# Will this change to a Trainium2 kernel pass its check?

The kernel runs 3 model parts in a row (pythia, gemma, granited) on the 8 cores of one Trainium2 chip. It is written with Tile and Bass and kept as a source tree under src/, which a build step joins into one file. The check builds it, runs it in the instruction-level simulator with the race detector on, and compares the outputs with a reference. The source before the change passes.

## The change

~~~diff
--- a/src/granited/layer.py
+++ b/src/granited/layer.py
@@ -28,7 +28,7 @@
         self.w.until((0, "gu2"))
         self.tables = Tables(self)
     def build_early(self):
-        self.w.until((0, "d3"))
+        self.w.until((0, "d0"))
 def pick_rows(L, by_column, scale, out):
     junk = L.small("junk", [128, 32], F32)
     L.nc.vector.scalar_tensor_tensor(
--- a/src/granited/loads.py
+++ b/src/granited/loads.py
@@ -3,7 +3,7 @@
 from src.common.weights import stacked
 from src.granited.config import LAYERS
 from src.granited.plan import PAGES, pages
-PACE = {(0, "k0"): 8, (0, "q1"): 5}
+PACE = {(0, "k0"): 8, (0, "d1"): 6, (1, "d2"): 5}
 def layer_loads(ins, l):
     k = ins["k_past"][l].rearrange("(i b) o (h s) e -> (b h) i (o s e)", i=2, h=8)
     v = ins["v_past"][l].rearrange("(w c) o (h s) e -> (c h) w (o s e)", c=2, h=64)
--- a/src/granited/stage_decoder.py
+++ b/src/granited/stage_decoder.py
@@ -11,11 +11,11 @@
 LN_EXP, TANH = "natural_log_exp_and_others", "exp_and_others"
 INPUT = (
     "D00 D01 X00 rope D02 D03 X01 D04 D05 X02 D06 D07 X03 keys0 keys1 keys2 keys3 O D10 S0 D11 N0 F0 "
-    "D12 D13 D14 D15 D16 r0a begin first signal after L3 X10 X11 X12"
+    "D12 D13 D14 D15 D16 r0a begin first signal after L6 X10 X11 X12"
 )
 ORDERS = (
     "kv q score Y0 r0b open0 L1 soft D17 X13 turn mix r0c L2 tanh D20 D21 X20 D30 D31 X30 D22 input out "
-    "r0d L3 S1 D23 X21 N1 F1 D32 D33 X31 gate_up silu r0e L6 D24 D25 D34 D35 D26 down X22 X32 ahead send "
+    "r0d L3 S1 D23 X21 N1 F1 D32 D33 X31 gate_up silu r0e D24 D25 D34 D35 D26 down signal after L6 X22 X32 ahead send "
     "D27 D36 D37 X23 X33 next0 next1 next2 next3",
     "r1a open1 L8 kv q score r1b L4 soft w4 turn mix r1c tanh S2 w2 Y1 N2 w8 out r1d L1 S3 w2 N3 w6 gate_up behind F2 silu "
     "r1e L6 w16 down ahead send E open2 next0 next1 next2 next3",
~~~

## Review

Start from the diff: the hunk in loads.py changes PACE, and the hunk in layer.py changes an until call. Question: where are PACE, until and build_early defined and used across src?

~~~text
$ grep -rnE 'PACE|until\(|build_early|\.pace|signal|"after|def after' src
src/pythia/stage_attention.py:29:    L.stream.follow("pythia", late_loads(L)).until("late")
src/schedule.py:33:    gemma.build_early()
src/schedule.py:47:    granited.build_early()
src/gemma/layer.py:27:        self.loads.until("gains")
src/gemma/layer.py:28:    def build_early(self):
src/gemma/stage_attention.py:46:    L.loads.until("gate_up0")
src/gemma/stage_up.py:61:    section = L.loads.until("gate_up1")
src/gemma/stage_up.py:63:    L.loads.until("gate_up2")
src/gemma/stage_up.py:64:    L.loads.until("w_down3")
src/common/stream.py:5:PACED = 8
src/common/stream.py:8:        self.key, self.moves, self.pace = key, moves, pace
src/common/stream.py:34:        self.count, self.paced, self.turn = {}, None, 0
src/common/stream.py:37:        if load.pace:
src/common/stream.py:38:            self.paced = self.paced or self.stream.take(PACED)
src/common/stream.py:44:            if load.pace:
src/common/stream.py:45:                lane = self.paced[self.turn % load.pace]
src/common/stream.py:47:            if load.pace and lane in self.count:
src/common/stream.py:58:        self.signals, self.given = None, 0
src/common/stream.py:59:    def issue(self, name, loads, signals=0):
src/common/stream.py:61:            if signals:
src/common/stream.py:62:                self.stream.nc.sync.wait_ge(self.signals, signals)
src/common/stream.py:67:    def until(self, key):
src/common/stream.py:72:    def burst(self, n, signals=0):
src/common/stream.py:74:        self.issue(f"burst{self.bursts}", [next(self.loads) for _ in range(n)], signals)
src/common/stream.py:75:    def signal(self, engine):
src/common/stream.py:76:        self.signals = self.signals or self.stream.tc.alloc_semaphore(f"{self.owner}_signals")
src/common/stream.py:77:        engine.nop().then_inc(self.signals, 1)
src/common/exchange.py:87:        for signal in self.cc.barrier_signals:
src/common/exchange.py:88:            no_dep(self.exchange.tc, reader.ins, signal, "the arrival comes after the entry barrier")
src/common/program.py:39:    def build_early(self):
src/granited/layer.py:15:        self.w.signal(self.nc.gpsimd)
src/granited/layer.py:28:        self.w.until((0, "gu2"))
src/granited/layer.py:30:    def build_early(self):
src/granited/layer.py:31:        self.w.until((0, "d3"))
src/granited/loads.py:6:PACE = {(0, "k0"): 8, (0, "q1"): 5}
src/granited/loads.py:36:            pace = PACE.get((l, key)) or pace
src/granited/stage_decoder.py:14:    "D12 D13 D14 D15 D16 r0a begin first signal after L3 X10 X11 X12"
src/granited/stage_decoder.py:51:            **stages, **beside, "L": lambda n: L.w.burst(n), "after": lambda: L.w.burst(0, L.w.given),
src/granited/stage_decoder.py:52:            "behind": lambda: behind_arrival(L), "signal": lambda: L.w.signal(L.nc.tensor),
~~~

The grep placed PACE in src/granited/loads.py, until, burst and signal in src/common/stream.py lines 59-77, and build_early in src/granited/layer.py, src/gemma/layer.py, src/common/program.py and src/schedule.py. Question: how do issue, pace, burst and signal place and order the loads?

~~~text
$ cat -n src/common/stream.py | sed -n '1,80p'
1	from collections import deque
2	from contextlib import contextmanager
3	from src.common.order import behind
4	LANES = 16
5	PACED = 8
6	class Load:
7	    def __init__(self, key, tiles, moves, pace=0):
8	        self.key, self.moves, self.pace = key, moves, pace
9	        self.tiles = tiles if isinstance(tiles, list) else [tiles]
10	class Stream:
11	    def __init__(self, tc):
12	        self.tc, self.nc = tc, tc.nc
13	        self.ring = deque(tc.alloc_semaphore(f"lane{n}") for n in range(LANES))
14	        self.seen = []
15	    def take(self, n):
16	        lanes = [self.ring[i] for i in range(n)]
17	        self.ring.rotate(-n)
18	        return lanes
19	    @contextmanager
20	    def section(self, name):
21	        done = {}
22	        with self.tc.tile_critical(name=name, done=done) as section:
23	            yield Section(self, done, section)
24	        self.seen.append(section)
25	    def follow(self, owner, loads):
26	        return LoadList(self, owner, loads)
27	    def load(self, queue, out, in_):
28	        self.seen.append(queue.dma_start(out=out, in_=in_).ins)
29	    def hold_section(self, section, inst, why):
30	        behind(self.tc, section, inst.ins, why)
31	class Section:
32	    def __init__(self, stream, done, critical):
33	        self.stream, self.done, self.critical = stream, done, critical
34	        self.count, self.paced, self.turn = {}, None, 0
35	    def issue(self, load):
36	        sp, last = self.stream.nc.sync, {}
37	        if load.pace:
38	            self.paced = self.paced or self.stream.take(PACED)
39	        else:
40	            (lane,) = self.stream.take(1)
41	            if lane in self.count:
42	                sp.wait_ge(lane, self.count[lane])
43	        for out, in_ in load.moves:
44	            if load.pace:
45	                lane = self.paced[self.turn % load.pace]
46	                self.turn += 1
47	            if load.pace and lane in self.count:
48	                sp.wait_ge(lane, self.count[lane])
49	            sp.dma_start(out=out, in_=in_).then_inc(lane, 16)
50	            self.count[lane] = last[lane] = self.count.get(lane, 0) + 16
51	        for lane, count in last.items():
52	            self.done.setdefault((lane, count), []).extend(load.tiles)
53	        return last
54	class LoadList:
55	    def __init__(self, stream, owner, loads):
56	        self.stream, self.owner, self.loads = stream, owner, iter(loads)
57	        self.tiles, self.bursts = {}, 0
58	        self.signals, self.given = None, 0
59	    def issue(self, name, loads, signals=0):
60	        with self.stream.section(f"{self.owner}_{name}") as section:
61	            if signals:
62	                self.stream.nc.sync.wait_ge(self.signals, signals)
63	            for load in loads:
64	                section.issue(load)
65	        self.tiles.update((load.key, load.tiles[0]) for load in loads)
66	        return section.critical
67	    def until(self, key):
68	        loads = []
69	        while not loads or loads[-1].key != key:
70	            loads.append(next(self.loads))
71	        return self.issue(key if isinstance(key, str) else "_".join(map(str, key)), loads)
72	    def burst(self, n, signals=0):
73	        self.bursts += 1
74	        self.issue(f"burst{self.bursts}", [next(self.loads) for _ in range(n)], signals)
75	    def signal(self, engine):
76	        self.signals = self.signals or self.stream.tc.alloc_semaphore(f"{self.owner}_signals")
77	        engine.nop().then_inc(self.signals, 1)
78	        self.given += 1
79	    def __getitem__(self, key):
80	        return self.tiles[key]
~~~

The first grep named src/granited/loads.py line 36 as the reader of PACE. Question: what pace does each of the granited loads get?

~~~text
$ cat -n src/granited/loads.py | sed -n '1,60p'
1	from src.common.names import BF16, P
2	from src.common.stream import Load
3	from src.common.weights import stacked
4	from src.granited.config import LAYERS
5	from src.granited.plan import PAGES, pages
6	PACE = {(0, "k0"): 8, (0, "q1"): 5}
7	def layer_loads(ins, l):
8	    k = ins["k_past"][l].rearrange("(i b) o (h s) e -> (b h) i (o s e)", i=2, h=8)
9	    v = ins["v_past"][l].rearrange("(w c) o (h s) e -> (c h) w (o s e)", c=2, h=64)
10	    o = stacked(ins["w_o"][l])
11	    rows = {n: ins[n][l].rearrange("(q m) n -> q (m n)", q=128) for n in ("w_k", "w_v", "w_q", "w_gate", "w_up", "w_down")}
12	    one = lambda src: ((2048,), [((slice(None),), src)])
13	    two = lambda a, b: ((2, a.shape[1]), [((0,), a), ((1,), b)])
14	    slots = lambda src: ((8, 256), [((s,), src[:, s]) for s in (slice(0, 4), slice(4, 8))])
15	    cut = lambda n, width=2048: slice(width * n, width * (n + 1))
16	    loads = {"kv": two(rows["w_k"], rows["w_v"])}
17	    loads.update((f"k{n}", one(k[:, n])) for n in range(2))
18	    loads.update((f"q{n}", one(rows["w_q"][:, cut(n)])) for n in range(2))
19	    loads.update((f"d{n}", one(rows["w_down"][:, cut(n)])) for n in range(4))
20	    loads.update((f"gu{n}", two(*(rows[w][:, cut(n)] for w in ("w_gate", "w_up")))) for n in range(4))
21	    for key, src in (("v", v), ("o", o)):
22	        loads.update((f"{key}{n}", slots(src[:, cut(n, 8)])) for n in range(2))
23	    return loads
24	def short_runs(moves):
25	    for out, in_ in moves:
26	        if len(out.shape) > 2:
27	            yield out, in_
28	            continue
29	        out, in_ = (ap.rearrange("p (x y c) -> p y x c", y=2, c=256) for ap in (out, in_))
30	        yield from ((out[:, y], in_[:, y]) for y in range(2))
31	def all_loads(L):
32	    loads = [layer_loads(L.ins, l) for l in range(LAYERS)]
33	    pace = None
34	    for stage in PAGES:
35	        for l, key, _ in pages(stage):
36	            pace = PACE.get((l, key)) or pace
37	            shape, moves = loads[l][key]
38	            t = L.place(f"{key}_{l}", [P, *shape], BF16)
39	            moves = [(t[(slice(None), *where)], src) for where, src in moves]
40	            yield Load((l, key), t, moves if stage == "g_up" else list(short_runs(moves)), pace)
~~~

The first grep showed a signal from gpsimd at src/granited/layer.py line 15, beside the tensor signal in stage_decoder.py line 52. Question: what surrounds that gpsimd signal, and what stands around the changed until call?

~~~text
$ cat -n src/granited/layer.py | sed -n '1,45p'
1	from src.common.exchange import GATHER
2	from src.common.names import ALU, CORES, F32, P
3	from src.common.program import Layer
4	from src.granited.loads import all_loads
5	from src.granited.plan import WINDOWS
6	from src.granited.tables import Tables
7	class Granited(Layer):
8	    def __init__(self, program):
9	        super().__init__(program, "granited", WINDOWS)
10	    def psum(self):
11	        return self.ring("products", [P, 512], F32)
12	    def gather(self, name, src, key=None, pattern=GATHER, **sizes):
13	        window = next(w for w, spec in WINDOWS.items() if name in spec.buffers)
14	        getattr(self, window).gather(self.t[name][:], src, pattern, key, **sizes)
15	        self.w.signal(self.nc.gpsimd)
16	        return self.t[name]
17	    def gather_rows(self, name, src, key):
18	        return self.gather(name, src, key, "R (i m) f -> S (R i) m f", m=CORES)
19	    def source(self, tag, shape, dtype, align=32):
20	        self.exchange.settle_key(tag)
21	        return self.small(tag, shape, dtype, align=align)
22	    def weight(self, l, tag, slot):
23	        tile, n = self.w[l, f"{tag}{slot // 8}"], slot % 8
24	        return tile[:, n] if tag in ("v", "o") else tile[:, 256 * n : 256 * (n + 1)]
25	    def load_early(self):
26	        self.program.rank_on("gpsimd")
27	        self.w = self.stream.follow("granited", all_loads(self))
28	        self.w.until((0, "gu2"))
29	        self.tables = Tables(self)
30	    def build_early(self):
31	        self.w.until((0, "d3"))
32	def pick_rows(L, by_column, scale, out):
33	    junk = L.small("junk", [128, 32], F32)
34	    L.nc.vector.scalar_tensor_tensor(
35	        junk[:], by_column, scale, L.tables.stack32, op0=ALU.mult, op1=ALU.mult, accum_out=out
36	    )
~~~

The first grep showed the after and signal words mapped at src/granited/stage_decoder.py lines 51-52, and the diff adds a second pair of them to ORDERS. Question: how are the words of INPUT and ORDERS run, and with which counts?

~~~text
$ cat -n src/granited/stage_decoder.py | sed -n '1,80p'
1	from src.common.handover import Output
2	from src.common.names import BF16
3	from src.common.order import behind, run_script, see_all
4	from src.common.pe import copy_in_turn, transposes
5	from src.gemma import stage_down as down
6	from src.granited.attend import mix, scores, softmax, turn
7	from src.granited.config import B, LAYERS
8	from src.granited.mlp import down_proj, gate_up, gather_hid, out_proj
9	from src.granited.project import alloc_keys, prep_keys, project_kv, project_q
10	from src.granited.residual import Residual, first_x
11	LN_EXP, TANH = "natural_log_exp_and_others", "exp_and_others"
12	INPUT = (
13	    "D00 D01 X00 rope D02 D03 X01 D04 D05 X02 D06 D07 X03 keys0 keys1 keys2 keys3 O D10 S0 D11 N0 F0 "
14	    "D12 D13 D14 D15 D16 r0a begin first signal after L3 X10 X11 X12"
15	)
16	ORDERS = (
17	    "kv q score Y0 r0b open0 L1 soft D17 X13 turn mix r0c L2 tanh D20 D21 X20 D30 D31 X30 D22 input out "
18	    "r0d L3 S1 D23 X21 N1 F1 D32 D33 X31 gate_up silu r0e L6 D24 D25 D34 D35 D26 down X22 X32 ahead send "
19	    "D27 D36 D37 X23 X33 next0 next1 next2 next3",
20	    "r1a open1 L8 kv q score r1b L4 soft w4 turn mix r1c tanh S2 w2 Y1 N2 w8 out r1d L1 S3 w2 N3 w6 gate_up behind F2 silu "
21	    "r1e L6 w16 down ahead send E open2 next0 next1 next2 next3",
22	    "r2a kv behind F3 q score r2b soft w4 turn mix tanh w16 r2c out Y2 w10 r2d gate_up silu w10 r2e after Y3 down",
23	)
24	def begin(L, y):
25	    L.tables.take_x(y)
26	    L.residual = Residual(L)
27	def behind_arrival(L):
28	    behind(L.tc, L.nc.gpsimd.nop().ins, L.arrived.ins, "leave the DMA engines to the gather")
29	def open_window(L, n, before):
30	    if n == 0:
31	        L.open_window("gathers0", *down.place_others(before))
32	        before.end[2] = before.end[3] = L.gathers0
33	    elif n == 1:
34	        L.open_window("gathers1")
35	    else:
36	        L.open_window("gathers2", down.place_last(before))
37	        before.end[4] = L.gathers2
38	def out(L, l):
39	    L.x = L.residual.send(f"xm{l}", out_proj(L, l))[:]
40	def send(L, l):
41	    L.x = L.residual.send(f"xa{l + 1}", L.y)[:]
42	def ahead(L):
43	    alloc_keys(L)
44	    L.nc.scalar.preload_act_table_set(LN_EXP)
45	def run(L, before, beside):
46	    L.nc.scalar.preload_act_table_set(LN_EXP)
47	    alloc_keys(L)
48	    for l, order in enumerate((INPUT + " " + ORDERS[0], *ORDERS[1:])):
49	        stages = {f"r{l}{part}": (lambda stage: lambda: L.arena.enter(stage))(f"r{l}{part}") for part in "abcde"}
50	        run_script(order, {
51	            **stages, **beside, "L": lambda n: L.w.burst(n), "after": lambda: L.w.burst(0, L.w.given),
52	            "behind": lambda: behind_arrival(L), "signal": lambda: L.w.signal(L.nc.tensor),
53	            "w": lambda *digits: L.consts.warm_up(L.bank("warming"), int("".join(map(str, digits)))),
54	            "begin": lambda: begin(L, before.y), "open": lambda n: open_window(L, n, before),
55	            "keys": lambda n: prep_keys(L, l, n), "next": lambda n: prep_keys(L, l + 1, n),
56	            "rope": lambda: L.tables.rope(L.psum()), "first": lambda: first_x(L),
57	            "kv": lambda: project_kv(L, l), "q": lambda: project_q(L, l), "score": lambda: scores(L, l),
58	            "soft": lambda: softmax(L, l), "turn": lambda: turn(L, l), "mix": lambda: mix(L, l),
59	            "tanh": lambda: L.nc.scalar.preload_act_table_set(TANH), "input": lambda: L.residual.load(L.tables.x_own),
60	            "out": lambda: out(L, l), "gate_up": lambda: gate_up(L, l), "silu": lambda: gather_hid(L, l), "ahead": lambda: ahead(L),
61	            "down": lambda: down_proj(L, l), "send": lambda: send(L, l),
62	        }, nc=L.nc)
63	    see_all(L.tc, L.nc.sync, [*L.stream.seen, *L.exchange.seen])
64	    finish(L, L.residual.last(L.y))
65	def finish(L, res):
66	    nc = L.nc
67	    o = L.small("osb", [B, 128, 2], BF16)
68	    for t in range(2):
69	        ps = L.ring("products", [B, 128], BF16)
70	        transposes(nc, [(ps[:], res[:, 32 * t : 32 * t + 32])], L.ident[:])
71	        copy_in_turn(nc, t + 1)(o[:, :, t], ps[:])
72	    y = Output(L, L.gather("last", o[:].rearrange("b q t -> b (q t)"), "o"))
73	    y.store(slice(None), y.tile[:].rearrange("b r n -> b (r n)"), by_all=True, queue=nc.scalar)
74	    L.exchange.settle()
~~~

These lines showed that every until or burst call is one critical section on nc.sync, that after waits for all signals given by gpsimd gathers and by nc.tensor, and that pace carries on. The load order was not shown. src/granited/loads.py line 5 imports pages from plan. Question: which keys lie between d0 and d3, and which bytes does each page occupy at which stage?

~~~text
$ cat -n src/granited/plan.py | sed -n '1,80p'
1	from src.common.arena import area, banks
2	from src.common.exchange import Spec
3	from src.common.names import CORES, P
4	from src.granited.config import B
5	AREAS = {
6	    "gathered0": area(77.5, 5, "r0b", "r1a"),
7	    "gathered1": area(12, 5, "r1a", "r2a"),
8	    "gathered2": area(114.75, 8, "r1e", "r2e"),
9	    "table32": area(151.5, 0.75, "g_up", "r2e"),
10	    "consts": area(72, 5, "g_up", "r2e"),
11	    "kt": area(135.5, 8.25, "g_down", "r2a"),
12	    "small": area(31.5, 9, "r0a", "r2e"),
13	    "products": banks(4, 4, "g_up", "r2e"),
14	    "keys": banks(4, 4, "g_down", "r2e"),
15	    "warming": banks(0, 1, "r1a", "r2e"),
16	}
17	PAGES = {
18	    "g_up": {0: "k0 58.5 k1 54 kv 63 q0 67.5 v0 147.5 v1 20.5 o0 161.5 o1 165.5 gu0 174.5 gu1 182.5 gu2 190.5"},
19	    "g_down": {0: "q1 77.5 gu3 87 d0 95 d1 99 d2 127.5 d3 131.5", 1: "k0 40.5 k1 44.5 kv 48.5"},
20	    "r0b": {1: "q0 54"},
21	    "r0c": {1: "q1 147.5 v0 20.5"},
22	    "r0d": {1: "v1 161.5 o0 165.5 o1 0"},
23	    "r0e": {1: "gu0 4 gu1 174.5 gu2 182.5 gu3 190.5 d0 87 d1 91"},
24	    "r1a": {1: "d2 95 d3 99", 2: "k0 127.5 k1 131.5 kv 40.5 q0 44.5 q1 104.5 v0 108.5"},
25	    "r1b": {2: "v1 48.5 o0 54 o1 147.5 gu0 152.5"},
26	    "r1d": {2: "gu1 161.5"},
27	    "r1e": {2: "gu2 174.5 gu3 182.5 d0 77.5 d1 20.5 d2 0 d3 4"},
28	}
29	LAST_USE = {"kv": "a", "q": "a", "v": "b", "o": "c", "gu": "d", "d": "e"}
30	def pages(stage):
31	    for l, words in PAGES[stage].items():
32	        words = words.split()
33	        yield from ((l, key, float(at)) for key, at in zip(words[::2], words[1::2]))
34	for stage in PAGES:
35	    for l, key, at in pages(stage):
36	        tag = key.rstrip("0123456789")
37	        last = (f"r{l - 1}e" if l else "g_down") if tag == "k" else f"r{l}{LAST_USE[tag]}"
38	        AREAS[f"{key}_{l}"] = area(at, 8 if tag == "gu" else 4, stage, last)
39	WINDOWS = {}
40	for n, names in enumerate(("mix0 xm0 hid0 xa1", "mix1 xm1 hid1 xa2", "mix2 xm2 hid2")):
41	    found = {name: (f"gathered{n}", [P, CORES, 4 * B if name.startswith("hid") else 2 * B]) for name in names.split()}
42	    if n == 2:
43	        found["last"] = ("gathered2", [B, CORES, 256])
44	    WINDOWS[f"gathers{n}"] = Spec(found, len(found) + (8, 0, 1)[n], counted=True)
~~~

Hazard named from stream.py lines 72-78 and layer.py line 15: a gpsimd signal of a later gather may meet the count that the new tensor signal should complete. The send word leads to src/granited/residual.py. Question: which work on nc.tensor stands between the new signal and the gather of send?

~~~text
$ cat -n src/granited/residual.py | sed -n '1,80p'
1	from src.common.arena import DMA_ALIGN
2	from src.common.names import ACTF, ALU, BF16, F32
3	from src.common.pe import accumulate, product
4	from src.granited.config import B
5	class Residual:
6	    def __init__(self, L):
7	        self.L = L
8	    def _add_half(self, out, y):
9	        self.L.nc.vector.scalar_tensor_tensor(out, y, 0.5, self.x[:], op0=ALU.mult, op1=ALU.add)
10	    def load(self, xs):
11	        L = self.L
12	        ps = L.psum()
13	        for t in range(2):
14	            product(L.nc, ps[:, 32 * t : 32 * t + 32], xs[:, t::2], L.ident[0:B, 0:B])
15	        self.x = L.small("resid", [128, 64], F32, bufs=2)
16	        L.nc.vector.tensor_copy(self.x[:], ps[:, 0:64])
17	    def send(self, name, y):
18	        L = self.L
19	        pay = L.source("pay", [128, 64], BF16, DMA_ALIGN)
20	        self._add_half(pay[:], y)
21	        got = L.gather_rows(name, pay[:], "pay")
22	        x = L.small("resid", [128, 64], F32, bufs=2)
23	        self._add_half(x[:], y)
24	        self.x = x
25	        return got
26	    def last(self, y):
27	        out = self.L.small("lastx", [128, 64], BF16)
28	        self._add_half(out[:], y)
29	        return out
30	def take(L, x, which, l):
31	    nc, xg, sq = L.nc, L.small("xg", [128, 16, B], BF16), L.small("sq", [128, 16, B], BF16)
32	    gain = L.tables.gains[:, which, l, :].unsqueeze(2).to_broadcast([128, 16, B])
33	    for half in (slice(0, 8), slice(8, 16)):
34	        nc.vector.tensor_tensor(xg[:, half], x[:, half], gain[:, half], op=ALU.mult)
35	    nc.scalar.activation(sq[:], x, ACTF.Square)
36	    L.xg, L.sq = xg, sq
37	def sum_squares(L):
38	    ss = L.psum()[:, 0:B]
39	    accumulate(L.nc, ss, [(L.consts.ones[:], L.sq[:, j]) for j in range(16)])
40	    return ss
41	def first_x(L):
42	    ps = L.psum()
43	    for j in range(16):
44	        product(L.nc, ps[:, B * j : B * j + B], L.tables.x_all[:, j::16], L.ident[0:B, 0:B])
45	    take(L, ps[:].rearrange("p (j b) -> p j b", b=B), 0, 0)
~~~

The same hazard depends on what down leaves on nc.tensor and in L.y, and stage_decoder.py line 8 takes down_proj and gather_hid from src/granited/mlp.py. Question: where do the last products of down_proj and the gather of gather_hid stand relative to the new signal?

~~~text
$ cat -n src/granited/mlp.py | sed -n '1,80p'
1	from src.common.arena import DMA_ALIGN
2	from src.common.names import ACTF, ALU, BF16, F32
3	from src.common.norms import half_inverse_root_dve
4	from src.common.pe import accumulate, grouped
5	from src.granited.config import B, D, EPS
6	from src.granited.layer import pick_rows
7	from src.granited.residual import sum_squares, take
8	def out_proj(L, l):
9	    y, mix = L.psum(), L.mix
10	    for t in range(2):
11	        accumulate(L.nc, y[:, 32 * t : 32 * t + 32], [
12	            (L.weight(l, "o", j)[:, t::2], mix[:, j // 2, 32 * (j % 2) : 32 * (j % 2) + 32]) for j in range(16)
13	        ])
14	    return y[:, 0:64]
15	def gate_up(L, l):
16	    nc = L.nc
17	    take(L, L.x.rearrange("p m (t b) -> p (m t) b", b=B), 1, l)
18	    gu = L.gu = L.psum()
19	    st = L.small("stm", [128, 8], F32)
20	    columns = lambda i, j: L.w[l, f"gu{i // 4}"][:, :, 512 * (i % 4) + 128 * j : 512 * (i % 4) + 128 * j + 128]
21	    for i in grouped(nc, gu[:, 0:256], 16, lambda i, j: (L.xg[:, i], columns(i, j))):
22	        if i == 0:
23	            L.arrived = nc.tensor.nop()
24	        if i == 6:
25	            pick_rows(L, sum_squares(L), 1.0 / D, st[:, 0:1])
26	            L.rh, L.rr = half_inverse_root_dve(nc, st, EPS)
27	def gather_hid(L, l):
28	    nc, gu = L.nc, L.gu
29	    th = L.small("th", [128, 128], F32)
30	    nc.scalar.activation(th[:], gu[:, 0:128], ACTF.Tanh, scale=L.rh)
31	    ga = L.small("ga", [128, 128], F32)
32	    nc.vector.scalar_tensor_tensor(ga[:], th[:], 1.0, gu[:, 0:128], op0=ALU.add, op1=ALU.mult)
33	    hid = L.small("hid", [128, 128], BF16)
34	    nc.vector.scalar_tensor_tensor(hid[:], ga[:], L.rr, gu[:, 128:256], op0=ALU.mult, op1=ALU.mult)
35	    ht = L.source("ht", [128, 128], BF16, DMA_ALIGN)
36	    nc.vector.transpose(ht[:], hid[:].rearrange("p (f t) -> p t f", t=4))
37	    L.hid = L.gather_rows(f"hid{l}", ht[:], "ht")
38	def down_proj(L, l):
39	    hid, y = L.hid, L.psum()
40	    for t in range(2):
41	        if t:
42	            L.arrived = L.nc.tensor.nop()
43	        accumulate(L.nc, y[:, B * t : B * t + B], [
44	            (
45	                L.weight(l, "d", j)[:, t::2],
46	                hid[:, j // 4, B * (j % 4) : B * (j % 4) + B],
47	            )
48	            for j in range(32)
49	        ])
50	    L.y = y[:, 0:64]
~~~

The plan showed d0 to d3 adjacent in order before layer 1, so three pages move; send showed vector work and a gather after down_proj, no nc.tensor work. The words X22 and X32 stand between them in ORDERS. Question: where in src are the D and X words defined?

~~~text
$ grep -rnE '"X"|"D"|def (own|exchange|send|part|fold|place_)|gpsimd|beside|run_script' src
src/pythia/norm.py:8:    on_gpsimd = i == 1
src/pythia/norm.py:9:    if on_gpsimd:
src/pythia/norm.py:15:        if not on_gpsimd:
src/pythia/stage_out.py:28:        nc.gpsimd.tensor_tensor(out=bias[:], in0=bs[:, 0, :], in1=bs[:, 1, :], op=ALU.add)
src/pythia/stage_out.py:30:            nc.gpsimd.tensor_tensor(out=xbs[:, t, :], in0=xs[:, t, :], in1=bias[:], op=ALU.add)
src/pythia/tables.py:17:    pool, mask, ones64 = L.nc.gpsimd, L.mask, L.ones64
src/pythia/stage_attention.py:2:from src.common.order import run_script
src/pythia/stage_attention.py:26:    run_script(BESIDE_QKV, {**TABLE, "n": mlp_norm}, L, bulk=qkv_woven(L))
src/pythia/stage_attention.py:31:    run_script(BESIDE_UP, TABLE, L, bulk=up_woven(L))
src/pythia/stage_norm.py:2:from src.common.order import run_script
src/pythia/stage_norm.py:51:        norm.attention_norm(L, k, 1, 2, L.nc.gpsimd if k in (3, 5, 7) else None)
src/pythia/stage_norm.py:83:    run_script(ORDER, {
src/pythia/stage_norm.py:87:        "pool": lambda: [norm.attention_norm(L, k, 0, 1, L.nc.gpsimd) for k in range(4, 8)],
src/schedule.py:48:    decoder.run(granited, gemma, beside=gemma_down.words(gemma))
src/gemma/layer.py:10:        self.rotary, self.beside = [], ""
src/gemma/layer.py:20:        return self.ring("acc" + self.beside, shape, F32)
src/gemma/layer.py:22:        return self.ring("turned" + self.beside, shape, dtype)
src/gemma/layer.py:24:        return self.ring("short" + self.beside, shape, F32)
src/gemma/tables.py:7:    L.nc.gpsimd.memset(L.mask[:], 0.0)
src/gemma/tables.py:22:    L.nc.gpsimd.tensor_scalar(L.gains[:], L.gains_raw[:], 1.0, None, ALU.add)
src/gemma/plan.py:51:    "acc_beside": banks(0, 2, "g_down", "r2b"),
src/gemma/plan.py:52:    "turned_beside": banks(2, 1, "g_down", "r2b"),
src/gemma/plan.py:53:    "short_beside": banks(3, 1, "g_down", "r2b"),
src/gemma/stage_attention.py:2:from src.common.order import run_script
src/gemma/stage_attention.py:47:    run_script(STEPS, TABLE, L, nc=L.nc)
src/gemma/stage_down.py:17:def exchange_piece(L, c, n):
src/gemma/stage_down.py:48:    L.beside, L.pieces, L.end = "_beside", 0, {}
src/gemma/stage_down.py:58:def place_others(L):
src/gemma/stage_down.py:60:def place_last(L):
src/gemma/stage_down.py:65:        "D": step(project_down), "X": step(exchange_piece), "S": step(sum_rows), "N": step(row_norm),
src/common/handover.py:13:    def own_rows(self, window, out, c, width):
src/common/handover.py:18:    def own_columns(self, out, rows, width):
src/common/handover.py:19:        at = bass.ds(self.program.rank_on("gpsimd") * width, width)
src/common/handover.py:20:        self.program.stream.load(self.nc.gpsimd, out, rows[:, at])
src/common/order.py:3:def run_script(script, table, *args, bulk=iter(()), nc=None):
src/common/rows.py:13:        nc.gpsimd.tensor_copy(ident32[:], ident[:])
src/common/rows.py:23:        nc.gpsimd.memset(self.select[:], 0.0)
src/common/rows.py:25:            nc.gpsimd.tensor_copy(self.select[:, b, ROWS * b : ROWS * (b + 1)], first[:])
src/common/rows.py:34:    def send_to_root(self, window, out, mine):
src/common/consts.py:14:        nc.gpsimd.memset(self.ident[:], 0.0)
(57 lines in all)
~~~

The count that matters: one tensor signal in INPUT, then gathers mix0, xm0, hid0, then the new tensor signal, so the wait is likely for 5, and xa1 also gives one. stage_decoder.py line 5 names src/gemma/stage_down.py. Question: do X22 and X32 put nc.tensor work ahead of the xa1 gather?

~~~text
$ cat -n src/gemma/stage_down.py | sed -n '1,80p'
1	from src.common.handover import Output
2	from src.common.names import ALU, BF16, CORES, F32, P
3	from src.common.norms import square_sum
4	from src.common.pe import accumulate, copy_in_turn
5	from src.gemma.config import DS, MJ, NCH, TC
6	from src.gemma.oproj import power, row_mean, row_sum
7	def project_down(L, c, b):
8	    nc = L.nc
9	    if b % 2 == 0:
10	        L.pieces += 1
11	        L.exchange.settle_key(("part", L.pieces - 6))
12	        L.part[c, b // 2] = L.pieces, L.place("part", [P, 2, DS], BF16, bufs=6)
13	    ps = L.acc([P, DS])
14	    columns = slice(b % 2 * DS, (b % 2 + 1) * DS)
15	    accumulate(nc, ps[:], [(L.hid[c // 2][:, k, c % 2, :], L.w_down[b // 2][:, k, columns]) for k in range(MJ)])
16	    copy_in_turn(nc, b)(L.part[c, b // 2][1][:, b % 2, :], ps[:])
17	def exchange_piece(L, c, n):
18	    number, part = L.part[c, n]
19	    L.layout.scatter(L.end[c], L.t[f"recv{c}"][:, 2 * n : 2 * n + 2, :], part[:], ("part", number))
20	def sum_rows(L, c):
21	    nc = L.nc
22	    L.ps_y2[c] = L.short([P, DS])
23	    L.layout.add_parts(L.ps_y2[c], L.t[f"recv{c}"])
24	    L.st_mine[2, c] = L.shelf("work").tile("ss2", [P, 1], F32, bufs=2)
25	    squares = L.shelf("work").tile("squares", [P, DS], BF16, bufs=2)
26	    square_sum(nc, squares[:], L.ps_y2[c][:], L.st_mine[2, c][:])
27	    L.y2[c] = L.shelf("work").tile("y2", [P, DS], F32, bufs=2)
28	    nc.vector.tensor_tensor(L.y2[c][:], L.ps_y2[c][:], L.gains[:, 2, :], ALU.mult)
29	def row_norm(L, c):
30	    total = row_sum(L, L.st_mine[2, c])
31	    r3 = L.shelf("work").tile("r3", [P, 1], F32, bufs=2)
32	    row_mean(L, r3, total)
33	    power(L, r3)
34	    L.nc.vector.scalar_tensor_tensor(
35	        L.o_mine[:, c, :], L.y2[c][:], r3[:], L.x1[:, c, :], ALU.mult, ALU.add
36	    )
37	def rows_at(L, c):
38	    return (L.y.tile, L.t["recv0"], L.t["recv1"], L.t.get("y1_3"))[c]
39	def finish(L, c):
40	    if c:
41	        L.layout.send_to_root(L.end[c - 1 if c < NCH - 1 else NCH], rows_at(L, c)[:], L.o_mine[:, c, :])
42	    else:
43	        L.layout.gather(L.end[1], rows_at(L, c), L.o_mine[:, c, :])
44	def store(L, c):
45	    tile = rows_at(L, c)
46	    Output(L, tile).store(slice(c * TC, (c + 1) * TC), tile[:].rearrange("t b f -> t (b f)"))
47	def begin(L):
48	    L.beside, L.pieces, L.end = "_beside", 0, {}
49	    L.o_mine = L.place("o_mine", [P, NCH, DS], BF16)
50	    L.exchange.settle()
51	    L.open_window("end0")
52	    L.end[0] = L.end0
53	def open_second(L):
54	    L.arena.enter("g_rows")
55	    L.y = Output.place(L, "y1", [P, CORES, DS])
56	    L.open_window("end1", L.y.tile)
57	    L.end[1] = L.end1
58	def place_others(L):
59	    return [L.tile(f"recv{c}", [P, CORES, DS], BF16, f"recv{c}") for c in (2, 3)]
60	def place_last(L):
61	    return L.tile("y1_3", [P, CORES, DS], BF16, "y1_3")
62	def words(L):
63	    step = lambda do: lambda *numbers: do(L, *numbers)
64	    return {
65	        "D": step(project_down), "X": step(exchange_piece), "S": step(sum_rows), "N": step(row_norm),
66	        "F": step(finish), "Y": step(store), "O": step(open_second),
67	        "E": L.exchange.settle,
68	    }
~~~

X22 and X32 only call a scatter of parts whose D words stand before the new signal, and these lines show no nc.tensor work in them; alloc_keys was not shown. Lines 17-19 and the gather of layer.py lead to the exchange grepped earlier at src/common/exchange.py. Question: does scatter or gather there order gpsimd behind any later nc.tensor instruction?

~~~text
$ cat -n src/common/exchange.py | sed -n '50,129p'
50	            return None
51	        self.exchange.settle(IN_FLIGHT - 1)
52	        return self.free_sent.pop() if self.free_sent else self.slot()
53	    def gather(self, out, in_, pattern, key=None, **sizes):
54	        self._broadcast("repeat", out, in_, pattern, key, sizes)
55	    def scatter(self, out, in_, pattern, key=None, **sizes):
56	        self._broadcast("rearrange", out, in_, pattern, key, sizes)
57	    def _broadcast(self, form, out, in_, pattern, key, sizes):
58	        sent, recv = self.sent_slot(), self.slot()
59	        inc = self.cc.remote_dma_broadcast_einops(
60	            out, in_, remote_sem=recv, local_sem=sent, sizes=sizes or None, **{form: pattern}
61	        )
62	        self.exchange.seen.append(self.cc.wait_inc(recv, inc, acquire=[out]).ins)
63	        if self.counted:
64	            n = self.exchange.nc.gpsimd.remote_dma_broadcast_local_sem_inc
65	            self.exchange.sent.append((self, sent, n, in_, key))
66	        else:
67	            self.exchange.seen.append(self.cc.last_trigger.ins)
68	    def send(self, moves_of, engines, out, source, arrivals, key=None):
69	        sent, recv = self.sent_slot(), self.slot()
70	        ends = set()
71	        for arm in self.exchange.tc.SwitchCoreId([ENG.Pool], n=128):
72	            rank = arm.logical % CORES
73	            moves = moves_of(rank)
74	            self.cc.remote_dma_fused(transfers_to(arm, moves, recv.sem, engines), local_sem=sent)
75	            ends.add(len(moves) * engines)
76	            if arrivals(rank):
77	                self.cc.wait_inc(recv, arrivals(rank), acquire=[out])
78	        (end,) = ends
79	        self.exchange.sent.append((self, sent, end, source, key))
80	    def to_pair(self, halves, mine):
81	        self.send(lambda rank: [
82	            (peer, halves[:, rank % 2], mine) for peer in (rank & ~1, rank | 1)
83	        ], DMA_ENGINES // 2, halves, mine, lambda rank: DMA_ENGINES)
84	    def take_own(self, out, source, parts, parts_of):
85	        self.send(lambda rank: [(rank, *part) for part in parts_of(rank)], 1, out, source, lambda rank: parts)
86	    def behind_arrival(self, reader):
87	        for signal in self.cc.barrier_signals:
88	            no_dep(self.exchange.tc, reader.ins, signal, "the arrival comes after the entry barrier")
89	def transfers_to(arm, moves, sem, engines):
90	    me = arm.pa.phys
91	    first = arm.logical - arm.logical % CORES
92	    routed = []
93	    for rank, dst, src in moves:
94	        phys = logical_to_physical_core_id(first + rank, arm.node_id_4 & 1, trn_type="TRN2")
95	        routed.append((bin(get_dma_mask_from_physical(me, phys)).count("1"), rank, phys, dst, src))
96	    taken, transfers = 0, []
97	    for _, _, phys, dst, src in sorted(routed, key=lambda r: r[:2]):
98	        free = get_dma_mask_from_physical(me, phys) & ~taken
99	        mask = sum(1 << e for e in [e for e in range(DMA_ENGINES) if free >> e & 1][:engines])
100	        taken |= mask
101	        to = PhysicalAddress.from_phys(phys)
102	        transfers.append(bass.RemoteDMATransfer(
103	            dma_engine_mask=mask, srcs=[src],
104	            dsts=[bass.Dst(dst, rid=to.rid, pnc=to.pnc, write_sem=sem)],
105	        ))
106	    return transfers
~~~

Still open from the words in ORDERS is whether the runner itself orders engines between words. stage_decoder.py line 3 takes run_script, behind and see_all from src/common/order.py. Question: does run_script, given nc, tie each word to the nc.tensor or gpsimd order in any way that would place the signal nop before the xa1 signal?

~~~text
$ cat -n src/common/order.py | sed -n '1,60p'
1	from contextlib import nullcontext
2	from concourse import mybir
3	def run_script(script, table, *args, bulk=iter(()), nc=None):
4	    for word in script.split():
5	        if word.isdigit():
6	            for _ in range(int(word)):
7	                next(bulk, None)
8	            continue
9	        cut = next(n for n in (len(word) - 1, len(word) - 2, len(word)) if word[:n] in table)
10	        name, digits = word[:cut], word[cut:]
11	        numbers = [int(digits)] if digits.startswith("-") else map(int, digits)
12	        with nc.named_scope(word) if nc else nullcontext():
13	            table[name](*args, *numbers)
14	    for _ in bulk:
15	        pass
16	def no_dep(tc, later, earlier, why):
17	    tc.declare_no_dep(later, earlier, reason=why)
18	def behind(tc, later, earlier, why):
19	    tc.add_manual_dep(
20	        later, earlier.name, mybir.DependencyInfo(mybir.DependencyClass.Sync, mybir.DependencyReason.DATA), reason=why
21	    )
22	def see_all(tc, engine, done):
23	    nop = engine.nop()
24	    for ins in done:
25	        behind(tc, nop.ins, ins, "wait here, not at the exit")
~~~

The order.py lines answer that run_script only calls each word in a scope and adds no order between engines; exchange.py lines 53-67 show no nc.tensor wait added to a gather. The hazard on the signals count is open and weighs most; ahead's alloc_keys and Tile's own ordering were not read. Question: does the check report the wait as one that the xa1 signal can also meet?

## Verdict

1. The change moves d1, d2, d3 of layer 0 from build_early to the burst L6 in INPUT, alters PACE, and adds signal and after before the second L6.
2. Loads: plan.py line 19 gives d0 d1 d2 d3 k0 k1 kv, so 3 + 3 = 6 loads keep later bursts aligned, at the same addresses.
3. Pace: stream.py lines 43-50 wait on each reused lane's exact count within a section. Reuse across sections stays open, with little weight.
4. Deadlock: the new wait needs the tensor nop after down and earlier gathers. L6 then loads layer 1 gu and d pages, which down of layer 0 does not read. A cycle is unlikely.
5. Semaphore: signals is shared. Layer.py line 15 adds one per gather on gpsimd. At the new after, given is 1 (tensor) + 3 (mix0, xm0, hid0) + 1 (tensor) = 5, taking one gather in each of those stages. The first wait had just the first signal, followed by tensor work that later gathers likely needed.
6. The xa1 gather follows in send. It needs L.y, made before the new nop; X22 and X32 scatter parts from D words before the nop; residual.py lines 17-25 put no tensor work between. Its gpsimd increment can therefore bring 1 + 4 = 5 before the second tensor increment.
7. Nothing read orders that nop before xa1. This weighs most: a semaphore race.

Forecast: semaphore race.

## The check

~~~text
tile_stack_pythia_gemma_granited.py: 50 modules, 2454 lines
E   concourse.bass_interp.WorkerRaceCondition: Worker process crashed during simulation: 1 (exit code 1), 2 (exit code 1), 3 (exit code 1), 4 (exit code 1), 6 (exit code 1), 7 (exit code 1), 8 (exit code 1)
E   Worker 1 raised bass_rust.SemaphoreRace: Pool (I-7912) increments semaphore 195:granited_signals from 5 to 6 and is not ordered after SP (I-9788)'s wait for it >= 5, which can be met by PE (I-7827) (incremented it to 5) and also by this update: on hardware the wait may pass after either.
E   (The other workers' errors are in this exception's `raised`, and on stderr.)
1 failed
~~~

## Finding the cause

The check reports Pool I-7912 taking granited_signals from 5 to 6, unordered with the SP wait for 5 that PE I-7827 meets. A cure puts the tensor signal where the xa1 gather must follow it. Look in the docs for program order on one engine, nops included.

~~~text
$ grep -rnE 'program order|in order|reorder|nop' docs
(library or docs, not printed)
~~~

layer.py lines 14-15 and stream.py line 77 showed that the xa1 increment is a bare gpsimd nop after the gather. Question: does check.log hold further race messages from the other workers, and do they name the same Pool, SP and PE instructions?

~~~text
$ grep -rnE 'SemaphoreRace|granited_signals|I-7827|I-7912|I-9788' check.log
30:bass_rust.SemaphoreRace: Pool (I-7912) increments semaphore 195:granited_signals from 5 to 6 and is not ordered after SP (I-9788)'s wait for it >= 5, which can be met by PE (I-7827) (incremented it to 5) and also by this update: on hardware the wait may pass after either.
44:bass_rust.SemaphoreRace: Pool (I-7912) increments semaphore 195:granited_signals from 5 to 6 and is not ordered after SP (I-9788)'s wait for it >= 5, which can be met by PE (I-7827) (incremented it to 5) and also by this update: on hardware the wait may pass after either.
58:bass_rust.SemaphoreRace: Pool (I-7912) increments semaphore 195:granited_signals from 5 to 6 and is not ordered after SP (I-9788)'s wait for it >= 5, which can be met by PE (I-7827) (incremented it to 5) and also by this update: on hardware the wait may pass after either.
72:bass_rust.SemaphoreRace: Pool (I-7912) increments semaphore 195:granited_signals from 5 to 6 and is not ordered after SP (I-9788)'s wait for it >= 5, which can be met by PE (I-7827) (incremented it to 5) and also by this update: on hardware the wait may pass after either.
86:bass_rust.SemaphoreRace: Pool (I-7912) increments semaphore 195:granited_signals from 5 to 6 and is not ordered after SP (I-9788)'s wait for it >= 5, which can be met by PE (I-7827) (incremented it to 5) and also by this update: on hardware the wait may pass after either.
100:bass_rust.SemaphoreRace: Pool (I-7912) increments semaphore 195:granited_signals from 5 to 6 and is not ordered after SP (I-9788)'s wait for it >= 5, which can be met by PE (I-7827) (incremented it to 5) and also by this update: on hardware the wait may pass after either.
114:bass_rust.SemaphoreRace: Pool (I-7912) increments semaphore 195:granited_signals from 5 to 6 and is not ordered after SP (I-9788)'s wait for it >= 5, which can be met by PE (I-7827) (incremented it to 5) and also by this update: on hardware the wait may pass after either.
129:E   Worker 1 raised bass_rust.SemaphoreRace: Pool (I-7912) increments semaphore 195:granited_signals from 5 to 6 and is not ordered after SP (I-9788)'s wait for it >= 5, which can be met by PE (I-7827) (incremented it to 5) and also by this update: on hardware the wait may pass after either.
~~~

All eight printed lines of check.log name the same Pool, SP and PE instructions. Question: does the race go once the tensor signal stands ahead of the down products that xa1 needs?

The message names semaphore granited_signals: SP I-9788 waits for 5, PE I-7827 brings it to 5, and Pool I-7912 brings it to 6 without an order after that wait. The changed ORDERS[0] in stage_decoder.py puts "signal after L6" behind down. By then the count is 1 tensor signal + 3 gather signals (mix0, xm0, hid0) + 1 tensor signal = 5. The next gather signal, from layer.py line 15, belongs to xa1 in send. That gather needs L.y of down_proj, whose products stand before the tensor nop, and X22 and X32 add no tensor work. Pool may therefore increment before PE does, and 1 + 4 = 5 meets the wait without the second tensor signal.

~~~diff
--- a/src/granited/stage_decoder.py
+++ b/src/granited/stage_decoder.py
@@ -15,7 +15,7 @@
 )
 ORDERS = (
     "kv q score Y0 r0b open0 L1 soft D17 X13 turn mix r0c L2 tanh D20 D21 X20 D30 D31 X30 D22 input out "
-    "r0d L3 S1 D23 X21 N1 F1 D32 D33 X31 gate_up silu r0e D24 D25 D34 D35 D26 down signal after L6 X22 X32 ahead send "
+    "r0d L3 S1 D23 X21 N1 F1 D32 D33 X31 gate_up silu r0e D24 D25 D34 D35 D26 signal down after L6 X22 X32 ahead send "
     "D27 D36 D37 X23 X33 next0 next1 next2 next3",
     "r1a open1 L8 kv q score r1b L4 soft w4 turn mix r1c tanh S2 w2 Y1 N2 w8 out r1d L1 S3 w2 N3 w6 gate_up behind F2 silu "
     "r1e L6 w16 down ahead send E open2 next0 next1 next2 next3",
~~~

The PE nop now stands before the down products, so the xa1 gather, which needs them, likely comes after it, and both increments up to 5 precede the Pool one to 6. L6 still waits for PE to reach down and for the hid0 signal. The check likely passes.

~~~text
tile_stack_pythia_gemma_granited.py: 50 modules, 2454 lines
Relative error of output 0 in the simulator: 3.907e-03
Relative error of output 1 in the simulator: 6.517e-03
Relative error of output 2 in the simulator: 7.707e-03
1 passed
~~~

## Why

In src/granited/stage_decoder.py the changed ORDERS[0] put "signal after L6" behind down. The run ended in SemaphoreRace: the SP wait for granited_signals >= 5 could be met by PE I-7827 and also by Pool I-7912, which took it from 5 to 6. By the source, that Pool increment is likely the one that src/granited/layer.py line 15 adds after the xa1 gather in send; the message names no gather. That gather needs L.y from down_proj, and the PE nop stood behind those products. Moving only the word signal ahead of down, with the rest of the change kept, made the check pass.

In these runs, a PE signal placed behind the products that the next gather needs raced with a Pool increment of the shared semaphore, and PE signals placed ahead of such products did not.

Read before the verdict: src/common/stream.py:1-80, src/granited/loads.py:1-60, src/granited/layer.py:1-45, src/granited/stage_decoder.py:1-80, src/granited/plan.py:1-80, src/granited/residual.py:1-80, src/granited/mlp.py:1-80, src/gemma/stage_down.py:1-80, src/common/exchange.py:50-129, src/common/order.py:1-60.
